# Will this change to a Trainium2 kernel pass its check?

The kernel runs 3 model parts in a row (unet, mamba780, pythia1b) on the 8 cores of one Trainium2 chip. It is written with Tile and Bass and kept as a source tree under src/, which a build step joins into one file. The check builds it, runs it in the instruction-level simulator with the race detector on, and compares the outputs with a reference. The source before the change passes.

## The change

~~~diff
--- a/src/mamba/output.py
+++ b/src/mamba/output.py
@@ -35,7 +35,7 @@
     mm.then_inc(k.sem("mo.pe24"), 1)
     a.wait_ge(k.sem("mo.pe24"), 1)
     a.copy(s["p24"][:], bank[0:96, :]).then_inc(k.sem("mo.p24"), 1)
-    here, sent = k.sem("mg.r24"), k.sem("mg.l")
+    here, sent = k.sem("mg.r24"), k.sem("mo.l")
     p.wait_ge(k.sem("mg.sq"), 1)
     to_all(k, s["ssg24"][:].unsqueeze(2), s["ssq"][128 - LAST : 128, 2:3], "R p i -> S p R i", here, sent)
     p.wait_ge(k.sem("mo.p24"), 1)
--- a/src/schedule.py
+++ b/src/schedule.py
@@ -1,3 +1,4 @@
+from concourse import mybir
 from src.common import arena, stream
 from src.common.exchange import GAIN, PIECES, arrival, on_rank0_wait, sends_done
 from src.common.kernel import BF
@@ -143,7 +144,7 @@
 def pythia_layer(k):
     b = k.ps
     k.sp.wait_ge(k.sem("mo.xp"), 1)
-    k.sp.wait_ge(k.sem("mg.r24"), 64)
+    k.sp.wait_ge(k.sem("mo.l"), 64)
     stream.issue(k, pythia.L_PO, pythia.out(k) + pythia.down(k, 1))
     m_output.sum24(k, b[6])
     rows.partial_send(k, 0)
@@ -197,7 +198,7 @@
         on_rank0_wait(k, f"mo.rows{j}", GAIN, f"y1.{j}")
     k.pool.wait_ge(k.sem("po.y"), 16)
     k.pool.wait_ge(k.sem("agl"), PIECES * 5)
-    k.pool.wait_ge(k.sem("mg.l"), 16 * 10)
+    k.pool.wait_ge(k.sem("mg.l"), 16 * 6)
     k.pool.wait_ge(k.sem("mr.l"), 16 * 3)
     sends_done(k, 4)
 def store(k, out, dram):
@@ -218,8 +219,9 @@
         pythia_layer(k)
         last_rows(k, y1)
         k.sp.wait_ge(*stream.loaded(k, pythia.L_DN1))
-    store(k, k.outs[0], y0)
-    for j, i in enumerate(rows.BLOCKS):
-        store(k, k.outs[1][128 * i : 128 * i + 128], y1[j])
-    k.nc.sync.dma_start(out=k.outs[2], in_=k.sb["y2row"][:])
+    with k.tc.manual_schedule(engines={mybir.EngineType.SP}):
+        store(k, k.outs[0], y0)
+        for j, i in enumerate(rows.BLOCKS):
+            store(k, k.outs[1][128 * i : 128 * i + 128], y1[j])
+        k.nc.sync.dma_start(out=k.outs[2], in_=k.sb["y2row"][:])
 
~~~

## Review

The diff moves a send-side semaphore in src/mamba/output.py from mg.l to mo.l, makes SP wait for mo.l at 64 in place of mg.r24, and puts the stores under manual_schedule. What does src/mamba/output.py do around that hunk, and which waits and sends stand around it?

~~~text
$ cat -n src/mamba/output.py | sed -n '1,75p'
1	from src.common.exchange import to_all
2	from src.common.kernel import ALU, AXIS, BF
3	from src.common.roots import by_act
4	from src.common.stream import RING, TURN, ring
5	from src.common.turn import columns, turn
6	from src.mamba.config import EPS, INNER, LAST
7	from src.mamba.plan import L_O
8	def residual_rows(k, bank_a, bank_b):
9	    s, a = k.sb, k.act
10	    wide, fold, x = bank_a[:].bitcast(BF), bank_b[:].bitcast(BF), s["xrow"]
11	    rows = columns(wide[0:LAST], 8) + columns(fold[0:LAST], 2)
12	    turn(k, [(dst, s["yT"][:, ch, 384 - LAST : 384]) for ch, dst in enumerate(rows)]).then_inc(k.sem("mo.xp"), 1)
13	    by = x[:, 0:1280].rearrange("p (r q) -> p r q", q=160)
14	    a.wait_ge(k.sem("mo.xp"), 1)
15	    a.copy(by[:, :, 0:128], wide[0:LAST, 0:1024].rearrange("p (r q) -> p r q", q=128))
16	    for h in range(2):
17	        a.copy(by[:, :, 128 + h : 160 : 2], fold[0:LAST, 128 * h : 128 * h + 128].rearrange("p (r c) -> p r c", r=8)).then_inc(k.sem("mo.x"), 1)
18	    a.wait_ge(k.sem("mo.x"), 2)
19	    a.copy(x[:, 1280:1536], x[:, 0:256]).then_inc(k.sem("mo.x"), 1)
20	def residual_turn(k, bank):
21	    s, pe, a, x = k.sb, k.pe, k.act, k.sb["xrow"]
22	    turned = bank[:].bitcast(BF)[:, 0 : 12 * LAST]
23	    pe.wait_ge(k.sem("mo.x"), 3)
24	    turn(k, zip(columns(turned, 12, LAST), columns(x[:], 12))).then_inc(k.sem("mo.xp"), 1)
25	    a.wait_ge(k.sem("mo.xp"), 2)
26	    a.copy(s["xres"][:].rearrange("p c t -> p (c t)"), turned).then_inc(k.sem("mo.x"), 1)
27	def partial24(k, bank):
28	    s, pe, a, p = k.sb, k.pe, k.act, k.pool
29	    pe.wait_ge(ring(k, L_O), TURN * (L_O // RING + 1))
30	    pe.wait_ge(k.sem("mg.t"), 1)
31	    for m in range(3):
32	        for n in range(3):
33	            mm = pe.matmul(bank[32 * n : 32 * n + 32, :], s["gT24"][:, m], s["wor"][:, m, 512 * n : 512 * n + 512], start=(m == 0), stop=(m == 2),
34	                           tile_position=(0, 32 * n))
35	    mm.then_inc(k.sem("mo.pe24"), 1)
36	    a.wait_ge(k.sem("mo.pe24"), 1)
37	    a.copy(s["p24"][:], bank[0:96, :]).then_inc(k.sem("mo.p24"), 1)
38	    here, sent = k.sem("mg.r24"), k.sem("mg.l")
39	    p.wait_ge(k.sem("mg.sq"), 1)
40	    to_all(k, s["ssg24"][:].unsqueeze(2), s["ssq"][128 - LAST : 128, 2:3], "R p i -> S p R i", here, sent)
41	    p.wait_ge(k.sem("mo.p24"), 1)
42	    for n in range(3):
43	        to_all(k, s["r24"][:, :, 512 * n : 512 * n + 512], s["p24"][32 * n : 32 * n + LAST, :], "R (h a) c -> S (R a) h c", here, sent, h=2)
44	def sum24(k, bank):
45	    s, pe, v, dv = k.sb, k.pe, k.dve, k.sem("mo.dv24")
46	    bank_s = bank[:, 12 * LAST : 13 * LAST]
47	    pe.wait_ge(k.sem("mg.r24"), 64)
48	    for ch in range(12):
49	        for h in range(2):
50	            mm = pe.matmul(bank[:, LAST * ch : LAST * ch + LAST], s["r24"][:, h, 128 * ch : 128 * ch + 128], s["pick"][0:96, 32 + 24 * h : 56 + 24 * h],
51	                           start=(h == 0), stop=(h == 1))
52	    mm.then_inc(k.sem("mo.pe24"), 1)
53	    v.wait_ge(k.sem("mg.r24"), 64)
54	    v.tensor_reduce(s["rs24"][:], s["ssg24"][:], AXIS.X, ALU.add).then_inc(dv, 1)
55	    v.wait_ge(dv, 1)
56	    v.tensor_scalar(s["dgs"][:], s["eye"][0:LAST, 0:LAST], s["rs24"][:], None, ALU.mult).then_inc(dv, 1)
57	    pe.wait_ge(dv, 2)
58	    pe.matmul(bank_s, s["ones_f"][0:LAST, :], s["dgs"][:]).then_inc(k.sem("mo.pe24"), 1)
59	    v.wait_ge(k.sem("mo.pe24"), 3)
60	    v.tensor_scalar(s["rsb"][:], bank_s, 1.0 / INNER, EPS, ALU.mult, ALU.add).then_inc(dv, 1)
61	    by_act(k, s["rsb"][:], dv, 3, k.sem("mo.rs"), 1)
62	    v.wait_ge(dv, 4)
63	    y = bank[:, 0 : 12 * LAST].rearrange("p (c t) -> p c t", t=LAST)
64	    v.tensor_tensor(s["xf"][:], y, s["rsb"][:].unsqueeze(1).to_broadcast([128, 12, LAST]), ALU.mult).then_inc(dv, 1)
65	    v.wait_ge(dv, 5)
66	    v.wait_ge(k.sem("mo.x"), 4)
67	    v.tensor_tensor(s["xT"][:, 0:12], s["xf"][:], s["xres"][:], ALU.add).then_inc(dv, 1)
~~~

partial24 is the changed function: line 38 sets here to mg.r24 and sent to mg.l, and four to_all calls (line 40, three from line 43) use both. PE and DVE keep their mg.r24 waits at lines 47 and 53. What stands ahead of and behind the changed SP wait in src/schedule.py?

~~~text
$ cat -n src/schedule.py | sed -n '95,174p'
95	    for x in range(5):
96	        m_conv.activate(k, x)
97	    ssd.link(k, b[7])
98	    proj.gate(k, b[6], 1, "mg.z", 1)
99	    gate.copy_z(k, 1, b[6])
100	    ssd.turn(k)
101	    ssd.values(k)
102	    k.pe.wait_ge(k.sem("mf.ac"), 16)
103	    proj.gate(k, b[6], 0, "mg.z", 2)
104	    gate.copy_z(k, 0, b[6])
105	    gate.silu(k, 2)
106	    k.pe.wait_ge(k.sem("mf.ac"), 18)
107	    ssd.states(k, b[7], b[0])
108	    for c in (1, 0):
109	        gate.silu(k, c)
110	    ssd.inside(k, 2, b[4])
111	    rows.spread(k, 0, b[1])
112	    rows.spread(k, 1, b[2])
113	    ssd.carried(k, 2, b[7])
114	    gate.gate(k, 2, b[4])
115	    ssd.inside(k, 1, b[5])
116	    ssd.carried_pe(k, 1, b[0])
117	    ssd.inside(k, 0, b[3])
118	    rows.spread(k, 2, b[1], (k.sem("mr.rx"), 1))
119	    gate.turn(k, 2, b[6])
120	    ssd.carried_dve(k, 1, b[0])
121	    m_output.partial24(k, b[7])
122	    k.pe.wait_ge(k.sem("mg.t"), 2)
123	    k.pe.wait_ge(k.sem("ms.dv"), 13)
124	    m_output.residual_rows(k, b[4], b[6])
125	    gate.gate(k, 1, b[5])
126	    rows.partial_pe(k, 0, b[7], (k.sem("mo.p24"), 1))
127	    rows.partial_pe(k, 1, b[5], (k.sem("mg.dv"), 2))
128	    p_prep.gains(k)
129	    rows.copy(k, 0, b[7])
130	    rows.copy(k, 1, b[5])
131	    m_output.residual_turn(k, b[0])
132	    gate.turn(k, 1, b[1])
133	    gate.gate(k, 0, b[3])
134	    rows.partial_pe(k, 2, b[4], (k.sem("mo.x"), 3))
135	    gate.turn(k, 0, b[2])
136	    rows.copy(k, 2, b[4])
137	    rows.squares_send(k)
138	    rows.partial_pe(k, 3, b[0], (k.sem("mo.x"), 4))
139	    rows.copy(k, 3, b[0])
140	    load_table(k, SQRT)
141	    rows.partial_pe(k, 4, b[3], (k.sem("mg.out"), 3))
142	    rows.copy(k, 4, b[3])
143	def pythia_layer(k):
144	    b = k.ps
145	    k.sp.wait_ge(k.sem("mo.xp"), 1)
146	    k.sp.wait_ge(k.sem("mg.r24"), 64)
147	    stream.issue(k, pythia.L_PO, pythia.out(k) + pythia.down(k, 1))
148	    m_output.sum24(k, b[6])
149	    rows.partial_send(k, 0)
150	    rows.partial_pe(k, 5, b[1], (k.sem("mg.t"), 3))
151	    rows.copy(k, 5, b[1])
152	    rows.partial_send(k, 1)
153	    p_norm.mean(k, b[6][:, 312:336])
154	    rows.partial_pe(k, 6, b[2], (k.sem("mg.t"), 4))
155	    rows.copy(k, 6, b[2])
156	    rows.squares_scale(k)
157	    p_norm.variance(k, b[6][:, 336:360])
158	    load_table(k, EXP)
159	    rows.partial_pe(k, 7, b[7], rows.copied(k, 0))
160	    rows.partial_pe(k, 8, b[5], rows.copied(k, 1))
161	    p_norm.affine(k, 0, "ha")
162	    p_norm.affine(k, 1, "hm")
163	    p_output.begin(k)
164	    k.pe.wait_ge(*rows.copied(k, 2))
165	    for i, out in enumerate((b[4][:, 0:48], b[4][:, 48:96], b[6][:, 0:48])):
166	        p_qkv.project(k, i, out)
167	    rows.copy(k, 7, b[7])
168	    rows.copy(k, 8, b[5])
169	    rows.partial_send(k, 2)
170	    k.pe.wait_ge(*rows.copied(k, 3))
171	    p_qkv.finish(k, b[4][:, 0:96], b[6][:, 0:48], b[0])
172	    k.pe.wait_ge(*rows.copied(k, 5))
173	    p_attention.scores(k, b[3], b[1])
174	    p_attention.softmax(k, b[1])
~~~

The diff gives the send side a name of its own, mo.l, and lowers the final wait on mg.l from 16 * 10 to 16 * 6. Which lines of src/ use mg.l, mo.l, mg.r24 or r24, and does any semaphore or clear already carry the name mo.l?

~~~text
$ grep -rnE 'mg\.l|mo\.l|"[a-z]+\.l"|r24|\.l"|p24|ssg24|def to_all|def sem\b|manual_schedule|"agl"' src
src/mamba/output.py:37:    a.copy(s["p24"][:], bank[0:96, :]).then_inc(k.sem("mo.p24"), 1)
src/mamba/output.py:38:    here, sent = k.sem("mg.r24"), k.sem("mg.l")
src/mamba/output.py:40:    to_all(k, s["ssg24"][:].unsqueeze(2), s["ssq"][128 - LAST : 128, 2:3], "R p i -> S p R i", here, sent)
src/mamba/output.py:41:    p.wait_ge(k.sem("mo.p24"), 1)
src/mamba/output.py:43:        to_all(k, s["r24"][:, :, 512 * n : 512 * n + 512], s["p24"][32 * n : 32 * n + LAST, :], "R (h a) c -> S (R a) h c", here, sent, h=2)
src/mamba/output.py:47:    pe.wait_ge(k.sem("mg.r24"), 64)
src/mamba/output.py:50:            mm = pe.matmul(bank[:, LAST * ch : LAST * ch + LAST], s["r24"][:, h, 128 * ch : 128 * ch + 128], s["pick"][0:96, 32 + 24 * h : 56 + 24 * h],
src/mamba/output.py:53:    v.wait_ge(k.sem("mg.r24"), 64)
src/mamba/output.py:54:    v.tensor_reduce(s["rs24"][:], s["ssg24"][:], AXIS.X, ALU.add).then_inc(dv, 1)
src/mamba/rows.py:10:    deal(k, s["rx"][:, :, 0:1280], s["xt"][:, 0:3], "R (S a) i c -> S a i (R c)", k.sem("mr.x"), k.sem("mg.l"))
src/mamba/rows.py:28:        deal(k, k.sb["ssr"][32 * n : 32 * n + ROWS], k.sb["ssq"][:], "R (S a) i -> S a R i", k.sem("mr.s"), k.sem("mg.l"))
src/mamba/rows.py:53:    k.pool.wait_ge(k.sem("mg.r24"), 64)
src/mamba/rows.py:56:    deal(k, k.sb["rb"][:, BLOCKS[j]], k.sb["pb"][:, j] if j < 2 else k.sb["pb2"][:], "R (S a) c -> S (R a) c", k.sem(f"mr.r{j}"), k.sem("mr.l"))
src/mamba/plan.py:11:PLAN += pack("UG", 0, [("rx", (ROWS, 3, CH), BF), ("r24", (96, 2, CH), BF), ("link", (P, 384), BF), ("put2", (P, 2, 128), BF), ("pb", (P, 2, CH), BF),
src/mamba/plan.py:12:                       ("ssg24", (LAST, 8), F32), ("ssr", (96, 8, 3), F32)])
src/mamba/plan.py:14:PLAN += pack("UG", 15360, [("p24", (96, 512), BF)])
src/pythia/output.py:34:    deal(k, s["rv"][:], s["po"][:].rearrange("p c t -> p (c t)"), "R p (S f) -> S p R f", k.sem("po.r"), k.sem("mg.l"))
src/pythia/output.py:49:    to_all(k, s["y2row"][:], s["y2s"][:], "R p c -> S p (R c)", k.sem("po.y"), k.sem("mg.l"))
src/schedule.py:126:    rows.partial_pe(k, 0, b[7], (k.sem("mo.p24"), 1))
src/schedule.py:146:    k.sp.wait_ge(k.sem("mg.r24"), 64)
src/schedule.py:199:    k.pool.wait_ge(k.sem("agl"), PIECES * 5)
src/schedule.py:200:    k.pool.wait_ge(k.sem("mg.l"), 16 * 10)
src/schedule.py:201:    k.pool.wait_ge(k.sem("mr.l"), 16 * 3)
src/common/exchange.py:4:def to_all(k, dst, src, pattern, arrived, local, **sizes):
src/common/exchange.py:13:    local = k.sem("agl")
src/common/kernel.py:20:    def sem(self, name):
src/unet/conv.py:36:        a.wait_ge(k.sem("agl"), PIECES * n)
src/unet/attention.py:105:        v.wait_ge(k.sem("agl"), PIECES * 3)
~~~

The grep shows mo.l absent from the old tree; mg.l is named at output.py 38, rows.py 10 and 28, pythia/output.py 34 and 49, and schedule.py 200. rows.py 53 keeps a Pool wait on mg.r24. How many sends do the rows.py lines issue, and do they touch r24, rx or p24 memory?

~~~text
$ cat -n src/mamba/rows.py | sed -n '1,75p'
1	from src.common.exchange import deal, to_rank0
2	from src.common.kernel import ALU, AXIS
3	from src.common.roots import by_pool
4	from src.mamba.config import CH, EPS, INNER, ROWS
5	BLOCKS = (2, 1, 0)
6	WHO = "ddadaaaaa"
7	def residual(k):
8	    s, p = k.sb, k.pool
9	    p.wait_ge(k.sem("un.y"), 4)
10	    deal(k, s["rx"][:, :, 0:1280], s["xt"][:, 0:3], "R (S a) i c -> S a i (R c)", k.sem("mr.x"), k.sem("mg.l"))
11	def repeat(k):
12	    k.pool.wait_ge(k.sem("mr.x"), 16)
13	    k.pool.tensor_copy(k.sb["rx"][:, :, 1280:CH], k.sb["rx"][:, :, 0:256]).then_inc(k.sem("mr.dup"), 1)
14	def spread(k, j, bank, *waits):
15	    s, i = k.sb, BLOCKS[j]
16	    for wait in ((k.sem("mr.dup"), 1), *waits):
17	        k.pe.wait_ge(*wait)
18	    for n in range(3):
19	        mm = k.pe.matmul(bank[32 * n : 32 * n + 32, :], s["eye_bf"][0:ROWS, 0:32], s["rx"][:, i, 512 * n : 512 * n + 512], tile_position=(0, 32 * n))
20	    mm.then_inc(k.sem("mr.sp"), 1)
21	    k.act.wait_ge(k.sem("mr.sp"), j + 1)
22	    k.act.copy(s["rxs"][:, i], bank[0:96, :]).then_inc(k.sem("mr.rx"), 1)
23	def squares_begin(k):
24	    k.pool.memset(k.sb["ssr"][:], 1.0)
25	def squares_send(k):
26	    k.pool.wait_ge(k.sem("mg.sq"), 3)
27	    for n in range(3):
28	        deal(k, k.sb["ssr"][32 * n : 32 * n + ROWS], k.sb["ssq"][:], "R (S a) i -> S a R i", k.sem("mr.s"), k.sem("mg.l"))
29	def squares_scale(k):
30	    v, dv, rs = k.dve, k.sem("mr.dv"), k.sb["rs"][:]
31	    v.wait_ge(k.sem("mr.s"), 48)
32	    v.tensor_reduce(rs, k.sb["ssr"][:].rearrange("p r i -> p i r"), AXIS.X, ALU.add).then_inc(dv, 1)
33	    v.wait_ge(dv, 1)
34	    v.tensor_scalar(rs, rs, 1.0 / INNER, EPS, ALU.mult, ALU.add).then_inc(dv, 1)
35	    k.pool.wait_ge(dv, 2)
36	    by_pool(k, rs).then_inc(k.sem("mr.pool"), 1)
37	def copied(k, x):
38	    return k.sem(f"mr.e{WHO[x]}"), WHO[: x + 1].count(WHO[x])
39	def partial_pe(k, x, bank, *waits):
40	    s, pe, i, n = k.sb, k.pe, BLOCKS[x // 3], x % 3
41	    for wait in ((k.sem("mg.t"), 2 + x // 3), *waits):
42	        pe.wait_ge(*wait)
43	    for m in range(3):
44	        mm = pe.matmul(bank[:], s["gT"][:, m, 128 * i : 128 * i + 128], s["wor"][:, m, 512 * n : 512 * n + 512], start=(m == 0), stop=(m == 2))
45	    mm.then_inc(k.sem("mr.pe"), 1)
46	def copy(k, x, bank):
47	    j, n = x // 3, x % 3
48	    eng = {"a": k.act, "d": k.dve}[WHO[x]]
49	    dst = (k.sb["pb"][:, j] if j < 2 else k.sb["pb2"][:])[:, 512 * n : 512 * n + 512]
50	    eng.wait_ge(k.sem("mr.pe"), x + 1)
51	    (eng.copy if WHO[x] == "a" else eng.tensor_copy)(dst, bank[:]).then_inc(copied(k, x)[0], 1)
52	def partial_send(k, j):
53	    k.pool.wait_ge(k.sem("mg.r24"), 64)
54	    for x in range(3 * j, 3 * j + 3):
55	        k.pool.wait_ge(*copied(k, x))
56	    deal(k, k.sb["rb"][:, BLOCKS[j]], k.sb["pb"][:, j] if j < 2 else k.sb["pb2"][:], "R (S a) c -> S (R a) c", k.sem(f"mr.r{j}"), k.sem("mr.l"))
57	def finish(k, j, bank, *waits):
58	    s, pe, v, i = k.sb, k.pe, k.dve, BLOCKS[j]
59	    for wait in ((k.sem(f"mr.r{j}"), 16), *waits):
60	        pe.wait_ge(*wait)
61	    for n in range(3):
62	        mm = pe.matmul(bank[32 * n : 32 * n + 32, :], s["pick"][:, 0:32], s["rb"][:, i, 512 * n : 512 * n + 512], tile_position=(0, 32 * n))
63	    mm.then_inc(k.sem("mr.fin"), 1)
64	    for wait in ((k.sem("mr.fin"), j + 1), (k.sem("mr.pool"), 1), (k.sem("mr.rx"), 3)):
65	        v.wait_ge(*wait)
66	    v.scalar_tensor_tensor(s["yb"][0:96, i], bank[0:96, :], s["rs"][:, i : i + 1], s["rxs"][:, i], ALU.mult, ALU.add).then_inc(k.sem("mr.y"), 1)
67	def send(k, dram, j):
68	    out = dram.rearrange("(s a) c -> s a c", s=8)
69	    def moves(r):
70	        return [(out[r, :, 512 * n : 512 * n + 512], k.sb["yb"][32 * n : 32 * n + ROWS, BLOCKS[j]]) for n in range(3)]
71	    k.pool.wait_ge(k.sem("mr.y"), j + 1)
72	    k.act.wait_ge(k.sem("mr.y"), j + 1)
73	    for dst, src in moves(0):
74	        k.act.dma_start(out=dst, in_=src).then_inc(k.sem(f"mo.own{j}"), 16)
75	    to_rank0(k, moves, f"mo.rows{j}")
~~~

The same grep placed rx, r24, ssg24, ssr and p24 in region UG in src/mamba/plan.py, and the final Pool waits in schedule.py near line 200. At which offsets do the named tiles lie, and which tiles are packed beside them?

~~~text
$ cat -n src/mamba/plan.py | sed -n '1,45p'
1	from concourse import bass
2	from src.common.arena import pack
3	from src.common.kernel import BF, F32, P
4	from src.mamba.config import BC, CH, CHUNKS, EXTRA, HEADS, LAST, MINE, ROWS, U, WIDTH
5	from src.unet.plan import LOADS as UNET_LOADS
6	KC = CHUNKS + EXTRA
7	PLAN = pack("CONST", 4096, [("tri", (P, 128), F32), ("ones_f", (P, 128), F32), ("mask4", (P, 512), BF), ("mask_f", (P, 512), F32)])
8	PLAN += pack("MW", 0, [("wub", (P, KC, WIDTH), BF), ("wz", (P, KC, MINE), BF), ("wdt", (P, KC, HEADS), BF)])
9	PLAN += pack("CONST", 1632, [("tri_bf", (P, 128), BF), ("dah", (P, 18), BF), ("dal", (P, 18), BF), ("gT24", (P, 3, 32), BF)])
10	PLAN += pack("MO", 0, [("wor", (P, 3, CH), BF)])
11	PLAN += pack("UG", 0, [("rx", (ROWS, 3, CH), BF), ("r24", (96, 2, CH), BF), ("link", (P, 384), BF), ("put2", (P, 2, 128), BF), ("pb", (P, 2, CH), BF),
12	                       ("ssg24", (LAST, 8), F32), ("ssr", (96, 8, 3), F32)])
13	PLAN += pack("UG", 9216, [("yb", (P, 3, 512), BF)])
14	PLAN += pack("UG", 15360, [("p24", (96, 512), BF)])
15	PLAN += pack("MA", 7680, [("rb", (P, 3, CH), BF)])
16	PLAN += pack("UA", 6400, [
17	    ("E", (P, 18, 128), BF), ("vald", (P, 3, MINE), BF), ("vald2", (P, 2, MINE), BF), ("S1", (P, MINE), BF), ("S2", (P, MINE), BF),
18	    ("ysum", (P, 2, MINE), F32)])
19	PLAN += pack("UA", 19456, [("wcol", (P, 10), BF), ("pick", (P, 80), BF)])
20	PLAN += pack("UA", 2560, [("xrow", (LAST, CH), BF), ("xres", (P, 12, LAST), BF)])
21	PLAN += pack("MA", 0, [("sq", (P, CHUNKS, 384), BF)])
22	PLAN += pack("MA", 0, [("sz", (P, 3, MINE), BF), ("mg", (P, 3, MINE), BF), ("gT", (P, 3, 384), BF), ("sqj", (P, MINE), BF)])
23	PLAN += pack("MA", 7680, [("Rb", (P, 384), F32), ("uS", (P, 5, 392), BF), ("valT", (P, 3, 384), BF), ("putT", (P, 384), BF), ("getT", (P, 384), BF)])
24	PLAN += pack("MA", 16992, [
25	    ("dg", (P, 20, 128), BF), ("dskip", (P, 3, 128), BF), ("mvrow", (17, 128), BF), ("trow", (4, 640), BF), ("brow3", (1, 18), BF),
26	    ("gcol", (P, 17), F32), ("tapc", (P, 20), F32), ("b18", (P, 18), F32), ("skc", (P, 3), F32), ("rst", (P, 3), F32),
27	    ("dx", (P, 18), F32), ("dl", (P, 18), F32), ("dt", (P, 18), F32), ("da", (P, 18), F32), ("na", (P, 6), F32), ("nrl", (P, 18), F32),
28	    ("tot", (P, 18), F32), ("er", (P, 18), F32), ("de", (P, 18), F32), ("et", (P, 18), F32), ("ssq", (P, 3), F32),
29	    ("rs", (96, 3), F32), ("rs24", (24, 1), F32), ("pickx", (P, 80), F32)])
30	PLAN += pack("UG", 12288, [("pb2", (P, CH), BF)])
31	PLAN += pack("MA", 16992, [("rxs", (96, 3, 512), BF)])
32	FIRST = UNET_LOADS
33	L_U, L_UX, L_BC, L_BCX, L_Z, L_ZX, L_KP, L_O = range(FIRST, FIRST + 8)
34	LOADS = FIRST + 8
35	def _rows(dst, src):
36	    by = src.rearrange("(r q) n -> r q n", q=160)
37	    return [(dst[:, 0:8], src.rearrange("(r q) n -> q r n", q=160)[0:128])] + [(dst[:, 8 + h], by[:, 128 + h : 160 : 2]) for h in range(2)]
38	def _extra(dst, src):
39	    last = src[1408:1440].rearrange("(c h) n -> c h n", h=2)
40	    return [(dst[:, 10], src[1280:1408]), (dst[0:96, 11], src[1440:1536]), (dst[0:16, 12:14], last)]
41	def loads(k):
42	    wub, w = k.sb["wub"], {x: k.ins[f"mamba780_w_{x}"] for x in "zu"}
43	    mine = w["u"][:, bass.ds(k.rank(k.sp) * MINE, MINE)]
44	    out = []
45	    for dst, src in ((wub[:, :, U:BC], mine), (wub[:, :, BC:WIDTH], w["u"][:, 3072:3328]), (k.sb["wz"], w["z"])):
~~~

The grep put to_all at src/common/exchange.py line 4, with a local semaphore as its last named argument. What does a send increment on arrival and on local completion, and what does the wait for finished sends cover?

~~~text
$ cat -n src/common/exchange.py | sed -n '1,60p'
1	from concourse.replica_groups import get_cc_xor_peer_info
2	from src.common.kernel import CORES
3	PIECES = 64
4	def to_all(k, dst, src, pattern, arrived, local, **sizes):
5	    return k.pool.remote_dma_broadcast_einops(dst, src, remote_sem=arrived, local_sem=local, repeat=pattern, sizes=sizes or None)
6	def deal(k, dst, src, pattern, arrived, local):
7	    return k.pool.remote_dma_broadcast_einops(dst, src, remote_sem=arrived, local_sem=local, rearrange=pattern)
8	def arrival(k, n, piece):
9	    return k.sem(f"ag{n % 2}{piece}")
10	def gather160(k, n, buf, wide, fold, cut, sem, value):
11	    width = wide.shape[1]
12	    js = width // 128
13	    local = k.sem("agl")
14	    def straight(piece, a, b):
15	        to_all(k, buf[:, 0:8, a:b], wide[:, a:b], "R p t -> S p R t", arrival(k, n, piece), local)
16	    k.pool.wait_ge(sem, value - 1)
17	    straight("A", 0, cut)
18	    k.pool.wait_ge(sem, value)
19	    for h in range(2):
20	        to_all(k, buf[:, 8 + h, 0:width], fold[h : 32 * js : 2, :], "R (j c) t -> S (R c) (j t)", arrival(k, n, "F"), local, j=js)
21	    straight("B", cut, width)
22	def engines(rank):
23	    mask = get_cc_xor_peer_info(rank, rank).peer_dma_mask
24	    return [e for e in range(16) if mask >> e & 1]
25	GAIN = sum(len(engines(r)) for r in range(1, CORES))
26	def to_rank0(k, moves, sem):
27	    for arm in k.pool.switch_core_id(n=128):
28	        r = arm.logical % CORES
29	        if r == 0:
30	            k.pool.nop()
31	            continue
32	        peer = get_cc_xor_peer_info(arm.logical, r)
33	        assert peer.peer_dma_mask == sum(1 << e for e in engines(r))
34	        todo = moves(r)
35	        for i, (dst, src) in enumerate(todo):
36	            mask = sum(1 << e for e in engines(r)[i :: len(todo)])
37	            k.pool.remote_dma(dst, src, k.sem(sem), k.sem("p2p"), peer.peer_pid, peer.peer_routing_id, mask)
38	def on_rank0_wait(k, sem, value, ready):
39	    for arm in k.pool.switch_core_id(n=128):
40	        if arm.logical % CORES == 0:
41	            k.pool.wait_ge(k.sem(sem), value)
42	        else:
43	            k.pool.nop()
44	    k.pool.nop().then_inc(k.sem(ready), 1)
45	def sends_done(k, calls):
46	    for arm in k.pool.switch_core_id(n=128):
47	        r = arm.logical % CORES
48	        if r:
49	            k.pool.wait_ge(k.sem("p2p"), calls * len(engines(r)))
50	        else:
51	            k.pool.nop()
~~~

The earlier read of schedule.py ended at line 174, before the final waits and the stores of the diff. Which waits stand at the end of last_rows, and what do the store helper and the body around the new manual_schedule block contain?

~~~text
$ cat -n src/schedule.py | sed -n '175,226p'
175	    ffn.up(k, b[0], range(0, 4))
176	    k.pe.wait_ge(k.sem("pq.dv"), 3)
177	    p_attention.turn(k, b[3], b[4])
178	    p_attention.mix(k, b[6])
179	    ffn.up(k, b[0], range(4, 8))
180	    load_table(k, GELU)
181	    ffn.gelu(k, b[0])
182	    p_output.partial(k, b[1])
183	    p_output.send(k, b[1])
184	    on_rank0_wait(k, "un.rows", GAIN, "y0.ok")
185	def last_rows(k, y1):
186	    b = k.ps
187	    rows.finish(k, 0, b[2], rows.copied(k, 8))
188	    rows.send(k, y1[0], 0)
189	    rows.finish(k, 1, b[5])
190	    rows.send(k, y1[1], 1)
191	    rows.finish(k, 2, b[7])
192	    p_output.reduce_dve(k)
193	    rows.send(k, y1[2], 2)
194	    p_output.rows(k, b[0])
195	    for j in range(3):
196	        k.pool.wait_ge(k.sem(f"mo.own{j}"), 48)
197	        on_rank0_wait(k, f"mo.rows{j}", GAIN, f"y1.{j}")
198	    k.pool.wait_ge(k.sem("po.y"), 16)
199	    k.pool.wait_ge(k.sem("agl"), PIECES * 5)
200	    k.pool.wait_ge(k.sem("mg.l"), 16 * 10)
201	    k.pool.wait_ge(k.sem("mr.l"), 16 * 3)
202	    sends_done(k, 4)
203	def store(k, out, dram):
204	    with k.tc.If(k.rank(k.sp) == 0):
205	        k.nc.sync.dma_start(out=out, in_=dram[:, :])
206	def run(k):
207	    arena.place(k, unet.PLAN)
208	    arena.place(k, mamba.PLAN)
209	    arena.place(k, pythia.PLAN)
210	    arena.banks(k)
211	    y0 = k.nc.dram_tensor("y0_rows", [512, 1280], BF)
212	    y1 = [k.nc.dram_tensor(f"y1_rows{j}", [128, 1536], BF) for j in range(3)]
213	    with arena.section(k, "unet"):
214	        unet_layer(k)
215	    with arena.section(k, "mamba", [("y0.ok", [y0]), *((f"y1.{j}", [y1[j]]) for j in range(3))]):
216	        mamba_stream(k, y0)
217	        mamba_layer(k, y0)
218	        pythia_layer(k)
219	        last_rows(k, y1)
220	        k.sp.wait_ge(*stream.loaded(k, pythia.L_DN1))
221	    store(k, k.outs[0], y0)
222	    for j, i in enumerate(rows.BLOCKS):
223	        store(k, k.outs[1][128 * i : 128 * i + 128], y1[j])
224	    k.nc.sync.dma_start(out=k.outs[2], in_=k.sb["y2row"][:])
~~~

Line 147 of schedule.py issues the pythia loads right after the changed SP wait. Where are stream.issue, the Pythia load tiles and the placement of region UG defined, so that the bytes those loads overwrite can be found?

~~~text
$ grep -rnE 'def issue|def loaded|L_PO|L_DN1|pack\(|def pack|"UG"|^def (out|down)|tile_critical|TileContext' src
src/mamba/plan.py:7:PLAN = pack("CONST", 4096, [("tri", (P, 128), F32), ("ones_f", (P, 128), F32), ("mask4", (P, 512), BF), ("mask_f", (P, 512), F32)])
src/mamba/plan.py:8:PLAN += pack("MW", 0, [("wub", (P, KC, WIDTH), BF), ("wz", (P, KC, MINE), BF), ("wdt", (P, KC, HEADS), BF)])
src/mamba/plan.py:9:PLAN += pack("CONST", 1632, [("tri_bf", (P, 128), BF), ("dah", (P, 18), BF), ("dal", (P, 18), BF), ("gT24", (P, 3, 32), BF)])
src/mamba/plan.py:10:PLAN += pack("MO", 0, [("wor", (P, 3, CH), BF)])
src/mamba/plan.py:11:PLAN += pack("UG", 0, [("rx", (ROWS, 3, CH), BF), ("r24", (96, 2, CH), BF), ("link", (P, 384), BF), ("put2", (P, 2, 128), BF), ("pb", (P, 2, CH), BF),
src/mamba/plan.py:13:PLAN += pack("UG", 9216, [("yb", (P, 3, 512), BF)])
src/mamba/plan.py:14:PLAN += pack("UG", 15360, [("p24", (96, 512), BF)])
src/mamba/plan.py:15:PLAN += pack("MA", 7680, [("rb", (P, 3, CH), BF)])
src/mamba/plan.py:16:PLAN += pack("UA", 6400, [
src/mamba/plan.py:19:PLAN += pack("UA", 19456, [("wcol", (P, 10), BF), ("pick", (P, 80), BF)])
src/mamba/plan.py:20:PLAN += pack("UA", 2560, [("xrow", (LAST, CH), BF), ("xres", (P, 12, LAST), BF)])
src/mamba/plan.py:21:PLAN += pack("MA", 0, [("sq", (P, CHUNKS, 384), BF)])
src/mamba/plan.py:22:PLAN += pack("MA", 0, [("sz", (P, 3, MINE), BF), ("mg", (P, 3, MINE), BF), ("gT", (P, 3, 384), BF), ("sqj", (P, MINE), BF)])
src/mamba/plan.py:23:PLAN += pack("MA", 7680, [("Rb", (P, 384), F32), ("uS", (P, 5, 392), BF), ("valT", (P, 3, 384), BF), ("putT", (P, 384), BF), ("getT", (P, 384), BF)])
src/mamba/plan.py:24:PLAN += pack("MA", 16992, [
src/mamba/plan.py:30:PLAN += pack("UG", 12288, [("pb2", (P, CH), BF)])
src/mamba/plan.py:31:PLAN += pack("MA", 16992, [("rxs", (96, 3, 512), BF)])
src/mamba/plan.py:51:def output_loads(k):
src/pythia/output.py:6:from src.pythia.plan import L_DN0, L_DN1, L_PO
src/pythia/output.py:16:    pe.wait_ge(ring(k, L_PO), TURN * (L_PO // RING + 1))
src/pythia/output.py:21:    for load in (L_DN0, L_DN1):
src/pythia/plan.py:5:PLAN = pack("PK", 0, [("kT", (P, 2, TOK, 128), BF), ("pwq", (P, CHUNKS, HEAD), BF), ("pwk", (P, CHUNKS, HEAD), BF), ("pwv", (P, CHUNKS, HEAD), BF),
src/pythia/plan.py:7:PLAN += pack("MA", 0, [("kp", (P, TOK, HEAD), BF)])
src/pythia/plan.py:8:PLAN += pack("UW", 0, [("wup", (P, CHUNKS, 128 * UP), BF)])
src/pythia/plan.py:10:PLAN += pack("SPARE", 3584, [("prow", (NROWS, 128), BF), ("pcol", (P, NROWS), F32), ("rot", (64, 64), BF)])
src/pythia/plan.py:11:PLAN += pack("UA", 1280, [("y2row", (TOK, 2048), BF)])
src/pythia/plan.py:12:PLAN += pack("UA", 6400, [
src/pythia/plan.py:18:PLAN += pack("MA", 0, [("rv", (P, 8, 2 * TOK), F32), ("po", (P, CHUNKS, TOK), F32), ("ysl", (P, 2, TOK), F32),
src/pythia/plan.py:20:L_VP, L_UP0, L_UP1, L_DN0, L_PO, L_DN1 = range(MAMBA_LOADS, MAMBA_LOADS + 6)
src/pythia/plan.py:35:def down(k, half):
src/pythia/plan.py:38:def out(k):
src/schedule.py:147:    stream.issue(k, pythia.L_PO, pythia.out(k) + pythia.down(k, 1))
src/schedule.py:220:        k.sp.wait_ge(*stream.loaded(k, pythia.L_DN1))
src/common/arena.py:10:def pack(region, byte, tensors):
src/common/arena.py:29:    with k.tc.tile_critical(name=name, done=done):
src/common/stream.py:5:def loaded(k, i):
src/common/stream.py:7:def issue(k, first, loads):
src/common/stream.py:14:def issue_by(eng, sem, parts):
src/unet/plan.py:16:    ("gA", (P, CHUNKS, POS), BF, "UG", 0),
src/unet/plan.py:17:    ("gB", (P, CHUNKS, POS), BF, "UG", 10240),
(42 lines in all)
~~~

mg.l has 1 + 3 sends in rows.py 10 and 27-28 and sends at pythia/output.py 34 and 49, so six calls match 16 * 6. In plan.py rx is 9216 bytes, r24 spans 9216-15360, and p24 spans 15360-16384. Where do the loads issued at schedule.py 147 land?

~~~text
$ cat -n src/pythia/plan.py | sed -n '1,50p'
1	from src.common.arena import pack
2	from src.common.kernel import BF, F32, P
3	from src.mamba.plan import L_KP, LOADS as MAMBA_LOADS
4	from src.pythia.config import CHUNKS, HEAD, NROWS, OWN, TOK, UP
5	PLAN = pack("PK", 0, [("kT", (P, 2, TOK, 128), BF), ("pwq", (P, CHUNKS, HEAD), BF), ("pwk", (P, CHUNKS, HEAD), BF), ("pwv", (P, CHUNKS, HEAD), BF),
6	                      ("vp", (P, TOK, HEAD), BF)])
7	PLAN += pack("MA", 0, [("kp", (P, TOK, HEAD), BF)])
8	PLAN += pack("UW", 0, [("wup", (P, CHUNKS, 128 * UP), BF)])
9	PLAN += [("wdown", (P, UP, 2048), BF, "MW", 0), ("pwo", (P, 2, 2048), BF, "MW", 32768)]
10	PLAN += pack("SPARE", 3584, [("prow", (NROWS, 128), BF), ("pcol", (P, NROWS), F32), ("rot", (64, 64), BF)])
11	PLAN += pack("UA", 1280, [("y2row", (TOK, 2048), BF)])
12	PLAN += pack("UA", 6400, [
13	    ("xT", (P, CHUNKS, TOK), BF), ("ha", (P, CHUNKS, TOK), BF), ("hm", (P, CHUNKS, TOK), BF), ("pgain", (P, 4, CHUNKS, TOK), BF), ("pt1", (P, CHUNKS, TOK), BF),
14	    ("xf", (P, OWN, TOK), F32), ("xsq", (P, OWN, TOK), BF), ("xh", (P, OWN, TOK), BF), ("rsb", (P, TOK), F32), ("lnm", (P, TOK), F32), ("lnr", (P, TOK), F32),
15	    ("dgs", (TOK, TOK), F32), ("qk", (P, 2, 2, TOK), BF), ("vT", (P, 2, TOK), F32), ("prod", (P, 2, TOK), F32), ("sS", (P, TOK), F32),
16	    ("pe1", (TOK, 130), BF), ("pT", (P, TOK), BF), ("dg2", (TOK, 2, TOK), F32), ("rp", (P, 2, TOK), F32), ("mixT", (P, 2, TOK), BF),
17	    ("upb", (P, UP, TOK), F32), ("hid", (P, UP, TOK), BF), ("eye8", (P, 128), BF)])
18	PLAN += pack("MA", 0, [("rv", (P, 8, 2 * TOK), F32), ("po", (P, CHUNKS, TOK), F32), ("ysl", (P, 2, TOK), F32),
19	                          ("y2s", (TOK, HEAD), BF), ("smx", (TOK, 4), F32)])
20	L_VP, L_UP0, L_UP1, L_DN0, L_PO, L_DN1 = range(MAMBA_LOADS, MAMBA_LOADS + 6)
21	def _thirds(dst, src, cuts):
22	    return [(dst[:, a:b], src[:, a:b]) for a, b in zip(cuts, cuts[1:])]
23	def _rows(x):
24	    return x.rearrange("(k p) n -> p k n", p=128)
25	def early(k):
26	    past = k.ins["pythia1b_k_past"].rearrange("b o s e -> s (b o) e")
27	    return [_thirds(k.sb["kp"], past, (0, 8, 16, 24))]
28	def attention(k, names):
29	    return [(k.sb[f"pw{x}"][:], _rows(k.ins[f"pythia1b_w_{x}"])) for x in names]
30	def values(k):
31	    return [_thirds(k.sb["vp"], k.ins["pythia1b_v_past"].rearrange("b o s e -> s (b o) e"), (0, 8, 16, 24))]
32	def up(k, half):
33	    cuts = (0, 3, 6, 8) if half == 0 else (8, 11, 14, 16)
34	    return [_thirds(k.sb["wup"], _rows(k.ins["pythia1b_w_up"]), cuts)]
35	def down(k, half):
36	    cuts = (0, 2, 3, 4) if half == 0 else (4, 6, 7, 8)
37	    return [_thirds(k.sb["wdown"], _rows(k.ins["pythia1b_w_down"]), cuts)]
38	def out(k):
39	    o, w = _rows(k.ins["pythia1b_w_o"]), k.sb["pwo"]
40	    return [[(w[:, 0], o[:, 0]), (w[:, 1, 0:1024], o[:, 1, 0:1024]), (w[:, 1, 1024:2048], o[:, 1, 1024:2048])]]
~~~

The grep placed pack and a tile_critical block with done in src/common/arena.py. How are regions placed, and what does done hand over to the code after the section?

~~~text
$ cat -n src/common/arena.py | sed -n '1,60p'
1	from contextlib import contextmanager
2	from src.common.kernel import BF, F32, P
3	BASE, END = 16640, 229344
4	SIZES = dict(CONST=8192, UW=33280, UG=23040, UA=19968, MO=9216, PK=49152, MA=27648, MW=29696, YT=7680, SPARE=4832)
5	START, _at = {}, BASE
6	for _name, _size in SIZES.items():
7	    START[_name] = _at
8	    _at += _size
9	assert _at <= END and not any(x % 256 for x in START.values()), START
10	def pack(region, byte, tensors):
11	    rows = []
12	    for name, shape, dtype in tensors:
13	        size = 2 if dtype == BF else 4
14	        for n in shape[1:]:
15	            size *= n
16	        rows.append((name, shape, dtype, region, byte))
17	        byte += (size + 31) // 32 * 32
18	    assert byte <= SIZES[region], (region, name, byte)
19	    return rows
20	def place(k, plan):
21	    for name, shape, dtype, region, byte in plan:
22	        k.sb[name] = k.nc.alloc_sbuf_tensor_at(name, list(shape), dtype, offset=START[region] + byte)
23	def banks(k):
24	    for i in range(8):
25	        k.ps[i] = k.nc.alloc_psum_tensor(f"bank{i}", [P, 512], F32)
26	@contextmanager
27	def section(k, name, ready=(), engines=("pe", "act", "dve", "pool", "sp")):
28	    k.sb.touched, k.ps.touched, done = frozenset(), frozenset(), {}
29	    with k.tc.tile_critical(name=name, done=done):
30	        yield
31	        tiles = [t[:] for t in (*(k.sb[n] for n in sorted(k.sb.touched)), *(k.ps[i] for i in sorted(k.ps.touched)))]
32	        for e in engines:
33	            fin = k.sem(f"{name}.{e}")
34	            getattr(k, e).nop().then_inc(fin, 1)
35	            done[(fin, 1)] = tiles
36	        for sem, tensors in ready:
37	            done[(k.sem(sem), 1)] = [t[:] for t in tensors]
~~~

The new block calls tc.manual_schedule with engines set to SP, which the grep showed nowhere in the old src. Where does the library define manual_schedule?

~~~text
$ grep -rnE manual_schedule lib/concourse
(library or docs, not printed)
~~~

The grep showed manual_schedule at tile_rust.pyi 667; its semantics stay open. With arena.py sizes, wdown ends at 187136 + 32768 = 219904 and pwo at 228096, beyond YT's start 216832 and SPARE's start 224512. Do xt (sent in rows.py 10) or other sent tiles lie there, and where does Pool issue that send and repeat?

~~~text
$ grep -rnE '"xt"|"yT"|"YT"|"SPARE"|"MW"|rows\.(residual|repeat)|gather160\(|"mr\.x"|"un\.y"|"mo\.xp"' src
src/mamba/proj.py:5:    y, w = k.sb["yT"], k.sb["wub"]
src/mamba/proj.py:10:    y, w = k.sb["yT"], k.sb["wdt"]
src/mamba/proj.py:11:    k.pe.wait_ge(k.sem("un.y"), 4)
src/mamba/proj.py:16:    whole(k, bank[:, 0:384], lambda ch: k.sb["wub"][:, ch, U + at : U + at + 128], lambda ch: k.sb["yT"][:, ch], k.sem("mj.pe"))
src/mamba/proj.py:18:    y, w = k.sb["yT"], k.sb["wz"]
src/mamba/norm.py:8:    y, sq = k.sb["yT"], k.sb["sq"]
src/mamba/output.py:12:    turn(k, [(dst, s["yT"][:, ch, 384 - LAST : 384]) for ch, dst in enumerate(rows)]).then_inc(k.sem("mo.xp"), 1)
src/mamba/output.py:14:    a.wait_ge(k.sem("mo.xp"), 1)
src/mamba/output.py:24:    turn(k, zip(columns(turned, 12, LAST), columns(x[:], 12))).then_inc(k.sem("mo.xp"), 1)
src/mamba/output.py:25:    a.wait_ge(k.sem("mo.xp"), 2)
src/mamba/rows.py:9:    p.wait_ge(k.sem("un.y"), 4)
src/mamba/rows.py:10:    deal(k, s["rx"][:, :, 0:1280], s["xt"][:, 0:3], "R (S a) i c -> S a i (R c)", k.sem("mr.x"), k.sem("mg.l"))
src/mamba/rows.py:12:    k.pool.wait_ge(k.sem("mr.x"), 16)
src/mamba/plan.py:8:PLAN += pack("MW", 0, [("wub", (P, KC, WIDTH), BF), ("wz", (P, KC, MINE), BF), ("wdt", (P, KC, HEADS), BF)])
src/pythia/plan.py:9:PLAN += [("wdown", (P, UP, 2048), BF, "MW", 0), ("pwo", (P, 2, 2048), BF, "MW", 32768)]
src/pythia/plan.py:10:PLAN += pack("SPARE", 3584, [("prow", (NROWS, 128), BF), ("pcol", (P, NROWS), F32), ("rot", (64, 64), BF)])
src/schedule.py:88:    rows.residual(k)
src/schedule.py:91:    rows.repeat(k)
src/schedule.py:145:    k.sp.wait_ge(k.sem("mo.xp"), 1)
src/common/exchange.py:10:def gather160(k, n, buf, wide, fold, cut, sem, value):
src/unet/output.py:7:    v, s, o, y, g, w, vec = k.dve, k.sb, k.sem("un.o"), k.sem("un.y"), k.sb["gB"], k.sb["wo"], k.sb["vec"]
src/unet/output.py:15:    gather160(k, 4, s["yT"], s["x0"][:, 0:384], s["x1"], CUT, y, 2)
src/unet/output.py:17:    pe, v, s, o, y = k.pe, k.dve, k.sb, k.sem("un.o"), k.sem("un.y")
src/unet/output.py:22:    v.tensor_copy(s["xt"][:, :, 0:128], bank[:, 0:512].rearrange("p (i c) -> p i c", i=4)).then_inc(y, 1)
src/unet/output.py:23:    v.tensor_copy(s["xt"][:, :, 128:160], bank[:, 512:640].rearrange("p (j c) -> p j c", j=4)).then_inc(y, 1)
src/unet/output.py:27:    k.sp.wait_ge(k.sem("un.y"), 4)
src/unet/output.py:28:    k.sp.dma_start(out=rows_view(dram)[:, :, 0:MINE], in_=k.sb["xt"][:]).then_inc(k.sem("un.own"), 16)
src/unet/output.py:30:    k.pool.wait_ge(k.sem("un.y"), 4)
src/unet/output.py:31:    to_rank0(k, lambda r: [(rows_view(dram)[:, :, MINE * r : MINE * r + MINE], k.sb["xt"][:])], "un.rows")
src/unet/plan.py:18:    ("xt", (P, 4, MINE), BF, "UA", 0),
src/unet/plan.py:55:    ("yT", (P, CHUNKS, 384), BF, "YT", 0),
src/unet/conv.py:42:    gather160(k, n, k.sb[buf], k.sb["h0"][:], k.sb["h1"], CUT, k.sem("un.h"), 2 * n + 2)
src/unet/load.py:15:    k.sp.dma_start(out=s["xt"][:], in_=ins["unet_x"].rearrange("(i p) c -> p i c", p=128)).then_inc(ld, 16)
src/unet/load.py:53:    turn_blocks(k, [(dst, s["xt"][:, i, 0:128]) for i, dst in enumerate(columns(wide, 4))])
src/unet/load.py:55:        mm = pe.transpose(fold[32 * i : 32 * i + 32, 0:128], s["xt"][:, i, 128:160], eye[:], tile_position=(0, 32 * i))
~~~

The grep showed the YT and MW strings on the plan lines of yT, wub/wz/wdt and wdown/pwo, and xt at UA byte 0; Pool issues residual at schedule.py 88 and repeat at 91. The sources sent in output.py and rows.py lie outside the loaded bytes. What manual_schedule does with the If and the dependencies was not read and stays open. Does the check pass the changed kernel?

## Verdict

1. The change counts the four partial24 sends on mo.l, makes SP wait for mo.l at 64 instead of mg.r24, lowers the final mg.l wait to 96, and puts the stores under manual_schedule.
2. Counts: output.py 40 and 43 make 1 + 3 sends, 4 * 16 = 64. mg.l keeps rows.py 10 (1), rows.py 28 (3), pythia/output.py 34 and 49 (likely one each): 6 * 16 = 96. The old 10 * 16 agrees. The grep shows no older mo.l.
3. Loads behind the SP wait: the second half of wdown ends at 219904 and pwo ends at 228096, so together they cover MW from byte 16384 on, yT and SPARE below byte 3584. The PE transposes of yT signal mo.xp, which SP still awaits; the last two gate projections stand ahead of them at schedule.py 98 and 103 of the listing. Sent tiles p24 (UG) and xt (UA) and ssq (MA) lie elsewhere. The norm.py read of yT was not opened; likely earlier.
4. Readers of r24 and ssg24 keep mg.r24 waits at output.py 47 and 53; Pool keeps rows.py 53. pb2 over r24 is written after mr.pe 7, behind sum24 on PE.
5. Deadlock: mo.l needs Pool's sends, whose producers are issued earlier; no SP load behind the wait feeds them, as far as read.
6. Open: manual_schedule semantics, stream.issue's ring and the semaphore supply were not read. The largest risk is manual_schedule around tc.If; it likely keeps dependency tracking and fixes order only. Likely a pass.

Forecast: passes.

## The check

~~~text
tile_stack_unet_mamba780_pythia1b.py: 39 modules, 1858 lines
Relative error of output 0 in the simulator: 2.766e-03
Relative error of output 1 in the simulator: 4.697e-03
Relative error of output 2 in the simulator: 5.477e-03
1 passed
~~~

## What the pass rests on

The check passed the kernel, so manual_schedule and the new count hold in the simulator. The changed SP wait stands directly before stream.issue, beside the mo.xp wait at schedule.py 146. Does stream.issue itself make SP wait for anything that would order the loads after the PE transposes of yT?

~~~text
$ cat -n src/common/stream.py | sed -n '1,30p'
1	RING = 8
2	TURN = 48
3	def ring(k, i):
4	    return k.sem(f"w{i % RING}")
5	def loaded(k, i):
6	    return ring(k, i), TURN * (i // RING + 1)
7	def issue(k, first, loads):
8	    for i, parts in enumerate(loads, first):
9	        assert len(parts) == 3
10	        if i >= RING:
11	            k.sp.wait_ge(ring(k, i), TURN * (i // RING))
12	        for dst, src in parts:
13	            k.sp.dma_start(out=dst, in_=src).then_inc(ring(k, i), 16)
14	def issue_by(eng, sem, parts):
15	    for dst, src in parts:
16	        eng.dma_start(out=dst, in_=src).then_inc(sem, 16)
~~~

The old readers of the overwritten bytes are likely ahead of mo.xp. Which SP waits and stream.issue calls exist in src/ before line 147?

~~~text
$ grep -rnE 'sp\.wait_ge|stream\.issue|RING =|TURN =' src
src/schedule.py:12:    k.sp.wait_ge(arrival(k, n, "B"), 16 * (n // 2 + 1))
src/schedule.py:15:    stream.issue(k, unet.L_C1, unet.taps(k, 1, TAPS[:2]))
src/schedule.py:28:    stream.issue(k, unet.L_C2, unet.taps(k, 2, TAPS) + q[:1])
src/schedule.py:31:    stream.issue(k, unet.L_K, key[:1] + q[1:] + key[1:])
src/schedule.py:33:    stream.issue_by(k.act, k.sem("w.v"), unet.value(k))
src/schedule.py:34:    stream.issue_by(k.act, k.sem("w.o"), unet.out(k))
src/schedule.py:38:    stream.issue_by(k.pool, k.sem("w.qkv"), pythia.attention(k, "q"))
src/schedule.py:41:    stream.issue(k, mamba.L_U, mamba.loads(k))
src/schedule.py:42:    stream.issue(k, pythia.L_KP, pythia.early(k))
src/schedule.py:43:    stream.issue(k, mamba.L_O, mamba.output_loads(k))
src/schedule.py:45:    stream.issue_by(k.pool, k.sem("w.dt"), mamba.dt_loads(k))
src/schedule.py:59:    stream.issue(k, pythia.L_VP, pythia.values(k) + pythia.up(k, 0) + pythia.up(k, 1))
src/schedule.py:61:    k.sp.wait_ge(k.sem("mj.pe"), 8)
src/schedule.py:62:    stream.issue(k, pythia.L_DN0, pythia.down(k, 0))
src/schedule.py:91:    stream.issue_by(k.pool, k.sem("w.qkv"), pythia.attention(k, "kv"))
src/schedule.py:146:    k.sp.wait_ge(k.sem("mo.xp"), 1)
src/schedule.py:147:    k.sp.wait_ge(k.sem("mo.l"), 64)
src/schedule.py:148:    stream.issue(k, pythia.L_PO, pythia.out(k) + pythia.down(k, 1))
src/schedule.py:221:        k.sp.wait_ge(*stream.loaded(k, pythia.L_DN1))
src/common/stream.py:1:RING = 8
src/common/stream.py:2:TURN = 48
src/common/stream.py:11:            k.sp.wait_ge(ring(k, i), TURN * (i // RING))
src/unet/output.py:27:    k.sp.wait_ge(k.sem("un.y"), 4)
src/unet/attention.py:5:RING = ((6, 7), (0, 1))
~~~

stream.py shows that SP waits only for the earlier load on the same ring inside issue, and the grep shows no further SP wait between schedule.py 62 and 146. So the mo.xp wait bears the order against yT. Does the kernel still pass when only that wait is gone and mo.l stays?

The SP wait for mo.xp at schedule.py 146 guards yT in region YT: bytes 216832 to 224512 are overwritten by the second half of wdown and by pwo. The PE transposes at mamba/output.py 12 read yT and come after partial24 on PE. mo.l at 64 vouches for partial24's matmuls and sends, not for these later transposes. Without mo.xp nothing read orders the loads behind that read, so the race detector should report a write by an SP load against the PE read of yT.

~~~diff
--- a/src/schedule.py
+++ b/src/schedule.py
@@ -143,7 +143,6 @@
     rows.copy(k, 4, b[3])
 def pythia_layer(k):
     b = k.ps
-    k.sp.wait_ge(k.sem("mo.xp"), 1)
     k.sp.wait_ge(k.sem("mo.l"), 64)
     stream.issue(k, pythia.L_PO, pythia.out(k) + pythia.down(k, 1))
     m_output.sum24(k, b[6])
~~~

Likely a data race: RaceCondition between the SP load of pwo or wdown and the PE transpose reading yT from residual_rows; the build likely succeeds.

~~~text
tile_stack_unet_mamba780_pythia1b.py: 39 modules, 1857 lines
E   concourse.bass_interp.WorkerRaceCondition: Worker process crashed during simulation: 1 (exit code 1), 2 (exit code 1), 3 (exit code 1), 6 (exit code 1), 7 (exit code 1), 8 (exit code 1)
E   Worker 1 raised bass_rust.RaceCondition: Single-core race (core 0)
E   WRITE(timed_kernel/pwo_221) without proper synchronization with prior op READ(timed_kernel/yT_144) which is PE instruction #1118, but this WRITE is only synchronized with PE instructions through #1113. The current op is SDMA packets on HWDGE queue of SP (qSPDynamicHW) engines 0,1,2,3,4,5,6,7,8,9,10,11,12,13,14,15 (#66 on engine 0).
E   Prior Instruction I-2486 :  PE Matmult out=[dt.bfloat16@bank4_set+512:[[1024, 24], [1, 128]]] in=[dt.bfloat16@timed_kernel/eye_bf_97_set:[[128, 128], [1, 128]], dt.bfloat16@timed_kernel/yT_144_set+1896:[[3840, 128], [1, 24]]] start_tensor_calc=True stop_tensor_calc=True is_transpose=True tile_size=(128, 32) tile_position=(0, 0)  layer=timed_kernel
E   Current Instruction I-2586 :  SP DMACopy wait:S[w5]>=96 out=[dt.bfloat16@timed_kernel/pwo_221_set:[[4096, 128], [1, 2048]]] in=[dt.bfloat16@pythia1b_w_o_set:[[2048, 128], [1, 2048]]] queue=qSPDynamicHW mode=Copy oob_is_err=True cce_op=AluOpType.bypass single_packet=False ant_dge_precooked=True  update:S[w5]+=16 layer=timed_kernel
E   Prior READ AP: PhysicalAccessPattern(ap=[[3840, 128], [1, 24]], offset=1896, dtype=dt.bfloat16, dynamic_ap_info=None, memref='timed_kernel/yT_144', memsetref='timed_kernel/yT_144_set', shape_register=None, bass_ap=None)
E   Current WRITE AP: PhysicalAccessPattern(ap=[[4096, 128], [1, 2048]], offset=0, dtype=dt.bfloat16, dynamic_ap_info=None, memref='timed_kernel/pwo_221', memsetref='timed_kernel/pwo_221_set', shape_register=None, bass_ap=None)
E   Shadow view of prior READ:1748
E   Shadow view of current WRITE:1776
E   Prior Instruction Traceback:
E     File "test_sim_stack_unet_mamba780_pythia1b.py", line 1161, in test_tile_stack_unet_mamba780_pythia1b
E       _rtest()
E     File "test_sim_stack_unet_mamba780_pythia1b.py", line 867, in test_tile_stack_unet_mamba780_pythia1b
E       _ret = tile_stack_unet_mamba780_pythia1b_kernel(tc, ins, outs)
E     File "src/main.py:9, in tile_stack_unet_mamba780_pythia1b_kernel
E       schedule__run(common_kernel__Kernel(tc, ins, outs))
E     File "src/schedule.py:217, in schedule__run
E       schedule__mamba_layer(k, y0)
E     File "src/schedule.py:125, in schedule__mamba_layer
E       mamba_output__residual_rows(k, b[4], b[6])
E     File "src/mamba/output.py:12, in mamba_output__residual_rows
E       common_turn__turn(k, [(dst, s["yT"][:, ch, 384 - mamba_config__LAST : 384]) for ch, dst in enumerate(rows)]).then_inc(k.sem("mo.xp"), 1)
E     File "src/common/turn.py:5, in common_turn__turn
E       instruction = k.pe.transpose(dst, src, eye[0:n, 0:n])
E   Current Instruction Traceback:
E     File "test_sim_stack_unet_mamba780_pythia1b.py", line 1161, in test_tile_stack_unet_mamba780_pythia1b
E       _rtest()
E     File "test_sim_stack_unet_mamba780_pythia1b.py", line 867, in test_tile_stack_unet_mamba780_pythia1b
E       _ret = tile_stack_unet_mamba780_pythia1b_kernel(tc, ins, outs)
E     File "src/main.py:9, in tile_stack_unet_mamba780_pythia1b_kernel
E       schedule__run(common_kernel__Kernel(tc, ins, outs))
E     File "src/schedule.py:218, in schedule__run
E       schedule__pythia_layer(k)
E     File "src/schedule.py:147, in schedule__pythia_layer
E       common_stream__issue(k, pythia_plan__L_PO, pythia_plan__out(k) + pythia_plan__down(k, 1))
E     File "src/common/stream.py:13, in common_stream__issue
E       k.sp.dma_start(out=dst, in_=src).then_inc(common_stream__ring(k, i), 16)
E   caused by RuntimeError: in instruction I-2586: OpDebugInfo(OpDebugInfoData { op_name: None, tensorizer_id: None, filename: Some("tile_stack_unet_mamba780_pythia1b.py"), lineno: Some(186), bass_funcname: Some("common_stream__issue"), kernel_name: Some("test_tile_stack_unet_mamba780_pythia1b:timed_kernel"), 
E   (The other workers' errors are in this exception's `raised`, and on stderr.)
1 failed
~~~

## Why

In src/schedule.py, SP waits for mo.xp and for mo.l at 64 before stream.issue loads pwo and the second half of wdown. By src/common/arena.py and the plans these loads overlap yT, which the PE transposes in residual_rows read; the last of them signals mo.xp. The changed kernel passed; with the mo.xp wait removed and mo.l kept, the detector reported a RaceCondition between the pwo write and a PE read of yT. That isolates mo.xp, a wait the change left in place. The runs do not isolate the move from mg.r24 to mo.l, the lowered mg.l count or manual_schedule. In these runs, the pwo load over yT held with SP's mo.xp wait ahead of it and raced when that wait was gone, although the mo.l wait remained.

Read before the verdict: src/mamba/output.py:1-75, src/schedule.py:95-174, src/mamba/rows.py:1-75, src/mamba/plan.py:1-45, src/common/exchange.py:1-60, src/schedule.py:175-226, src/pythia/plan.py:1-50, src/common/arena.py:1-60.
